# Will this change to a Trainium2 kernel pass its check?

The kernel runs 3 model parts in a row (mamba780, stable3, mt5d) on the 8 cores of one Trainium2 chip. It is written with Tile and Bass and kept as a source tree under src/, which a build step joins into one file. The check builds it, runs it in the instruction-level simulator with the race detector on, and compares the outputs with a reference. The source before the change passes.

## The change

~~~diff
--- a/src/mamba780/intake.py
+++ b/src/mamba780/intake.py
@@ -7,13 +7,14 @@
 def load(kit):
     nc, ins, m = kit.nc, kit.ins, {}
     rows = lambda name: ins["mamba780_" + name][:, :].rearrange("(p k) n -> p k n", k=KD)
-    m["x"] = kit.stream.fetch("m.x", [128, D], ins["mamba780_x"][:, :], BF16)
-    m["w_z"] = kit.stream.fetch("m.w_z", [128, KD, MINE], rows("w_z"), BF16)
+    m["x"] = kit.sbuf("m.x", [128, D], BF16)
+    nc.scalar.dma_start(out=m["x"][:], in_=ins["mamba780_x"][:, :])
     pid = kit.pid = nc.sync.partition_id()
+    m["w_val"] = kit.stream.fetch("m.w_val", [128, KD, MINE], rows("w_u")[:, :, ds(pid * MINE, MINE)], BF16)
     m["taps_rows"] = kit.sbuf("m.taps", [TAPS, 640], BF16)
     taps = ins["mamba780_taps"]
     kit.stream.load(m["taps_rows"], (m["taps_rows"][:, :MINE], taps[:, ds(pid * MINE, MINE)]), (m["taps_rows"][:, MINE:], taps[:, 3072:]))
-    m["w_val"] = kit.stream.fetch("m.w_val", [128, KD, MINE], rows("w_u")[:, :, ds(pid * MINE, MINE)], BF16)
+    m["w_z"] = kit.stream.fetch("m.w_z", [128, KD, MINE], rows("w_z"), BF16)
     m["g_a"] = small(kit, "g_a", KD, 0, BF16)
     nc.scalar.dma_start(out=m["g_a"][:], in_=ins["mamba780_g_a"][:].rearrange("(p k) -> p k", k=KD))
     m["w_dt"] = kit.sbuf("m.w_dt", [128, KD, H], BF16)
--- a/src/mt5d/ffn.py
+++ b/src/mt5d/ffn.py
@@ -17,9 +17,9 @@
     nc.vector.tensor_tensor(out=g1[:], in0=ps[:, 2:, :], in1=roots, op=ALU.mult)
     d["hid"] = kit.sbuf("d.hid", [128, 2, T], BF16)
     nc.vector.scalar_tensor_tensor(out=d["hid"][:], in0=g3[:], scalar=0.5, in1=g1[:], op0=ALU.mult, op1=ALU.mult)
-def send_hidden(kit, d):
+def send_hidden(kit, d, *more):
     d["every"] = kit.sbuf("d.all", [128, 8, 2 * T], BF16)
-    gather(kit, (d["every"][:], d["hid"][:].rearrange("p i t -> p (i t)"), "R p c -> S p R c"))
+    gather(kit, (d["every"][:], d["hid"][:].rearrange("p i t -> p (i t)"), "R p c -> S p R c"), *more)
 def down(kit, d):
     every = d["every"]
     ps = kit.bank(1, "d_down", [T, OUT])
--- a/src/mt5d/memory.py
+++ b/src/mt5d/memory.py
@@ -21,7 +21,7 @@
 def values(kit, d, r):
     if r == 0:
         d["vm"] = kit.sbuf("d.vm", [128, RT, MINE], BF16)
-    ps = kit.bank((3, 6, 7)[r % 3], f"vm_ps{r}", [128, MINE])
+    ps = kit.bank(2 + r % 2, f"vm_ps{r}", [128, MINE])
     over_k(kit, ps[:], [d["memT"][:, k, 128 * r : 128 * r + 128] for k in range(KD)], [d["w_cv"][:, k, :] for k in range(KD)])
     (kit.nc.vector.tensor_copy if r % 2 else kit.nc.scalar.copy)(d["vm"][:, r, :], ps[:])
 
--- a/src/mt5d/plan.py
+++ b/src/mt5d/plan.py
@@ -1,4 +1,4 @@
-from src.common.plan import ACTS, CONST, KT0, KT1, KT2, V0, WIN
+from src.common.plan import ACTS, CONST, KT0, KT1, KT2, V0, V1, WIN
 _A = ACTS + 23328
 SBUF = {
     "d.mem": (KT0 + 20480, 7680),
@@ -31,8 +31,8 @@
     **{f"d.g{i}": (WIN + 17472 + 768 * i, 768) for i in range(4)},
     "d.junk": (WIN + 20544, 768),
     "d.R": (WIN + 21312, 384),
-    "d.all": (ACTS, 3072),
-    "d.all2": (ACTS + 3072, 3072),
+    "d.all": (V1, 3072),
+    "d.all2": (V1 + 3072, 3072),
     "d.small": (_A, 512),
     "d.gain_rows": (ACTS + 19936, 1536),
 }
--- a/src/schedule.py
+++ b/src/schedule.py
@@ -9,9 +9,7 @@
 def start(kit, m, s):
     m.update(intake.load(kit))
     intake.load_out(kit, m)
-    loads.pieces(kit, s, "k", 0, 1)
-    loads.projection(kit, s, "q")
-    loads.pieces(kit, s, "k", 1, 2)
+    loads.pieces(kit, s, "k", 0, 2)
 def mamba780(kit, m, s, d, y0):
     qkv.window(kit, s, 0)
     warm_bank(kit, 2, 12)
@@ -22,14 +20,14 @@
     intake.steps_row(kit, m)
     project.steps(kit, m)
     decay.steps(kit, m)
-    project.gates(kit, m)
+    project.channels(kit, m, project.LINKS, 2)
     intake.taps(kit, m)
-    project.channels(kit, m, project.LINKS, 2)
+    project.channels(kit, m, project.VALUES, 3)
     project.tapped(kit, m, project.LINKS, 2)
     decay.decays(kit, m)
+    decay.fades(kit, m)
+    project.gates(kit, m)
     project.gated(kit, m)
-    decay.fades(kit, m)
-    project.channels(kit, m, project.VALUES, 3)
     intake.scalars(kit, m)
     decay.links(kit, m)
     project.tapped(kit, m, project.VALUES, 3)
@@ -49,7 +47,7 @@
     keys.units(kit, s, 8, 16, banks=WIDE)
 def stable3(kit, s, d, y0):
     kit.stream.hold(norm.normed(kit, s, y0))
-    for name in "kv":
+    for name in "qkv":
         loads.projection(kit, s, name)
     loads.pieces(kit, s, "k", 4, 12)
     norm.residual(kit, s, y0)
@@ -61,10 +59,11 @@
     qkv.project(kit, s, "v")
     qkv.fresh(kit, s)
     attention(kit, s, d, y0)
-    warm_bank(kit, 4, 20)
+    warm_bank(kit, 4, 6)
     stable_out.output(kit, s, 0)
     gather(kit, stable_out.send_y(kit, s, 0))
-    stable_out.output(kit, s, 1)
+    memory.keys(kit, d, 0)
+    memory.keys(kit, d, 1)
 def attention(kit, s, d, y0):
     for name in ("S", "G", "P", "pn", "dg"):
         s[name] = {}
@@ -74,8 +73,6 @@
     scores.softmax(kit, s, 0)
     keys.units(kit, s, 20, 32)
     loads.pieces(kit, s, "v", 0, 4)
-    mt5d_loads.memory(kit, d)
-    mt5d_loads.heads(kit, d, "ck", "cv")
     loads.pieces(kit, s, "v", 4, 8)
     scores.scores(kit, s, 1)
     values.spread(kit, s, 0)
@@ -91,19 +88,17 @@
     values.summed(kit, s, 0)
     mt5d_loads.heads(kit, d, "q", "k", "v", "cq")
     mt5d_loads.hidden(kit, d)
+    mt5d_loads.memory(kit, d)
+    mt5d_loads.heads(kit, d, "ck", "cv")
     mt5d_loads.outward(kit, d, "o")
     mt5d_loads.outward(kit, d, "co")
     mt5d_loads.down(kit, d)
     out.store(kit, y0[:, :1536])
     values.spread(kit, s, 2)
-    memory.transposed(kit, d)
-    memory.keys(kit, d, 0)
-    memory.keys(kit, d, 1)
     values.summed(kit, s, 1)
-    for r in range(5):
-        memory.values(kit, d, r)
     values.summed(kit, s, 2)
     stable_out.gather_mix(kit, s)
+    memory.transposed(kit, d)
 def mt5d(kit, s, d):
     y1 = s["every0"][:].rearrange("p r c -> p (r c)")
     stream.turned(kit, d, y1, "g_a")
@@ -116,11 +111,12 @@
     warm_bank(kit, 1, 12)
     selfattn.softmax(kit, d)
     selfattn.mixed(kit, d)
-    stream.send_heads(kit, d, "d.all", stable_out.send_y(kit, s, 1))
-    warm_bank(kit, 2, 20)
+    stream.send_heads(kit, d, "d.all")
+    for r in range(5):
+        memory.values(kit, d, r)
+    warm_bank(kit, 4, 4)
     stream.add_heads(kit, d, d["w_o"])
-    for part in range(2):
-        stable_out.store(kit, s, part)
+    stable_out.store(kit, s, 0)
     warm_bank(kit, 2, 3)
     stream.turned(kit, d, stream.copied(kit, d), "g_c")
     stream.roots(kit, d, stream.halves(d))
@@ -129,7 +125,8 @@
     warm_bank(kit, 3, 2)
     cross.attend(kit, d)
     stream.send_heads(kit, d, "d.all2")
-    warm_bank(kit, 2, 20)
+    stable_out.output(kit, s, 1)
+    warm_bank(kit, 2, 6)
     stream.add_heads(kit, d, d["w_co"])
     warm_bank(kit, 2, 4)
     stream.turned(kit, d, stream.copied(kit, d), "g_m")
@@ -138,9 +135,10 @@
     ffn.project(kit, d)
     stream.roots_row(kit, d)
     ffn.hidden(kit, d)
-    ffn.send_hidden(kit, d)
-    warm_bank(kit, 2, 20)
+    ffn.send_hidden(kit, d, stable_out.send_y(kit, s, 1))
+    warm_bank(kit, 2, 14)
     ffn.down(kit, d)
+    stable_out.store(kit, s, 1)
     ffn.finish(kit, d)
 def run(kit):
     m, s, d = {}, {"raw_k": {}, "raw_v": {}, "kT": {}, "ps": {}, "win": {}}, {"w_down": {}}
~~~

## Review

The diff moves d.all and d.all2 from ACTS to V1, moves loads, and reorders calls in src/schedule.py. This first look reads lines 1-80 of the schedule before the change: which calls stand around the moved calls there?

~~~text
$ cat -n src/schedule.py | sed -n '1,80p'
1	from src.common.consts import late_consts
2	from src.common.exchange import gather
3	from src.common.matmul import warm_bank
4	from src.common.types import BF16, ORDERED
5	from src.mamba780 import decay, intake, mix, out, project
6	from src.mt5d import cross, ffn, loads as mt5d_loads, memory, selfattn, stream
7	from src.stable3 import keys, loads, norm, out as stable_out, qkv, scores, values
8	WIDE = (4, 5, 6, 7)
9	def start(kit, m, s):
10	    m.update(intake.load(kit))
11	    intake.load_out(kit, m)
12	    loads.pieces(kit, s, "k", 0, 1)
13	    loads.projection(kit, s, "q")
14	    loads.pieces(kit, s, "k", 1, 2)
15	def mamba780(kit, m, s, d, y0):
16	    qkv.window(kit, s, 0)
17	    warm_bank(kit, 2, 12)
18	    intake.normed(kit, m)
19	    loads.vectors(kit, s)
20	    mt5d_loads.gains(kit, d)
21	    warm_bank(kit, 6, 4)
22	    intake.steps_row(kit, m)
23	    project.steps(kit, m)
24	    decay.steps(kit, m)
25	    project.gates(kit, m)
26	    intake.taps(kit, m)
27	    project.channels(kit, m, project.LINKS, 2)
28	    project.tapped(kit, m, project.LINKS, 2)
29	    decay.decays(kit, m)
30	    project.gated(kit, m)
31	    decay.fades(kit, m)
32	    project.channels(kit, m, project.VALUES, 3)
33	    intake.scalars(kit, m)
34	    decay.links(kit, m)
35	    project.tapped(kit, m, project.VALUES, 3)
36	    decay.values(kit, m)
37	    mix.mixed(kit, m)
38	    out.gather_mix(kit, m)
39	    late_consts(kit)
40	    qkv.window(kit, s, 1)
41	    qkv.window(kit, s, 2)
42	    keys.units(kit, s, 0, 8, banks=WIDE)
43	    step = out.output(kit, m)
44	    kit.stream.hold(step)
45	    loads.pieces(kit, s, "k", 2, 4)
46	    out.gather_y(kit, m, y0)
47	    norm.scalars(kit, s)
48	    mt5d_loads.gain_columns(kit, d)
49	    keys.units(kit, s, 8, 16, banks=WIDE)
50	def stable3(kit, s, d, y0):
51	    kit.stream.hold(norm.normed(kit, s, y0))
52	    for name in "kv":
53	        loads.projection(kit, s, name)
54	    loads.pieces(kit, s, "k", 4, 12)
55	    norm.residual(kit, s, y0)
56	    qkv.project(kit, s, "q")
57	    qkv.turned(kit, s, "q")
58	    qkv.project(kit, s, "k")
59	    qkv.queries(kit, s)
60	    qkv.turned(kit, s, "k")
61	    qkv.project(kit, s, "v")
62	    qkv.fresh(kit, s)
63	    attention(kit, s, d, y0)
64	    warm_bank(kit, 4, 20)
65	    stable_out.output(kit, s, 0)
66	    gather(kit, stable_out.send_y(kit, s, 0))
67	    stable_out.output(kit, s, 1)
68	def attention(kit, s, d, y0):
69	    for name in ("S", "G", "P", "pn", "dg"):
70	        s[name] = {}
71	    s["mixT"] = kit.sbuf("s.mixT", [80, 4, 96], BF16)
72	    keys.units(kit, s, 16, 20)
73	    scores.scores(kit, s, 0)
74	    scores.softmax(kit, s, 0)
75	    keys.units(kit, s, 20, 32)
76	    loads.pieces(kit, s, "v", 0, 4)
77	    mt5d_loads.memory(kit, d)
78	    mt5d_loads.heads(kit, d, "ck", "cv")
79	    loads.pieces(kit, s, "v", 4, 8)
80	    scores.scores(kit, s, 1)
~~~

The schedule before the change runs stable_out.output part 1 at line 67, before mt5d; the change moves it behind send_heads of d.all2. Lines 1-80 do not show mt5d. The diff places d.all and d.all2 at V1: which tiles does src/ place at V1 or at an offset from it, and at which address is V1?

~~~text
$ grep -rnE '\b(V1|V0|V2|KT0|KT1|KT2|ACTS|WIN|CONST)\b' src
src/stable3/plan.py:1:from src.common.plan import ACTS, CONST, KT0, KT1, KT2, V0, V1, V2, WIN
src/stable3/plan.py:3:_A = ACTS + 6880
src/stable3/plan.py:5:    "s.kT0": (KT0, 32768),
src/stable3/plan.py:6:    "s.kT1": (KT1, 32768),
src/stable3/plan.py:7:    "s.kT2": (KT2, 32768),
src/stable3/plan.py:8:    "s.w_q": (KT2, 12800),
src/stable3/plan.py:9:    "s.w_k": (KT2 + 12800, 12800),
src/stable3/plan.py:10:    "s.xn": (KT2 + 25600, 3072),
src/stable3/plan.py:11:    "s.hT": (KT2 + 28672, 3840),
src/stable3/plan.py:12:    **{f"s.k{i}": (V1 + PIECE * i, PIECE) for i in range(4)},
src/stable3/plan.py:13:    **{f"s.k{4 + i}": (V0 + PIECE * i, PIECE) for i in range(4)},
src/stable3/plan.py:14:    **{f"s.k{8 + i}": (V2 + PIECE * i, PIECE) for i in range(4)},
src/stable3/plan.py:15:    "s.w_v": (V1, 12800),
src/stable3/plan.py:16:    **{f"s.win{i}": (WIN + 8256 * i, 8256) for i in range(3)},
src/stable3/plan.py:17:    **{f"s.v{4 * i + q}": (at + PIECE * q, PIECE) for i, at in enumerate((V0, V1, V2)) for q in range(4)},
src/stable3/plan.py:18:    "s.w_next": (KT0, 6144),
src/stable3/plan.py:19:    "s.w_rest": (KT0 + 6144, 14336),
src/stable3/plan.py:20:    "s.all": (ACTS, 6144),
src/stable3/plan.py:22:    "s.every1": (V2, 3584),
src/stable3/plan.py:31:    "s.diag0": (CONST + 3808, 256),
src/stable3/plan.py:32:    "s.diag1": (ACTS + 17472, 256),
src/stable3/plan.py:33:    "s.diag2": (ACTS + 23840, 256),
src/mamba780/plan.py:1:from src.common.plan import ACTS, KT0, KT1, V2
src/mamba780/plan.py:2:_B = KT1 + 9216
src/mamba780/plan.py:4:    "m.w_pg": (KT0, 6144),
src/mamba780/plan.py:5:    "m.w_val": (KT0 + 6144, 9216),
src/mamba780/plan.py:6:    "m.w_z": (KT0 + 15360, 9216),
src/mamba780/plan.py:7:    "m.diags": (KT0 + 24576, 5120),
src/mamba780/plan.py:8:    "m.tanh": (KT0 + 29696, 1536),
src/mamba780/plan.py:9:    "m.tanh2": (KT0 + 31232, 1536),
src/mamba780/plan.py:10:    "m.u2": (KT1, 1280),
src/mamba780/plan.py:11:    "m.gate2": (KT1 + 1280, 1536),
src/mamba780/plan.py:12:    "m.vdt": (KT1 + 2816, 768),
src/mamba780/plan.py:13:    "m.w_dt": (KT1 + 3584, 160),
src/mamba780/plan.py:14:    "m.taps": (KT1 + 3744, 1280),
src/mamba780/plan.py:15:    "m.u": (KT1 + 5024, 1312),
src/mamba780/plan.py:16:    "m.skips": (KT1 + 6336, 768),
src/mamba780/plan.py:17:    "m.g_rows": (KT1 + 7104, 256),
src/mamba780/plan.py:18:    "m.row": (KT1 + 7360, 32),
src/mamba780/plan.py:19:    "m.skip": (KT1 + 7392, 32),
(87 lines in all)
~~~

V1 carries s.k0 to s.k3, s.w_v and s.v4 to s.v7 (stable3 plan lines 12, 15, 17), s.every1 sits at V2 and s.all at ACTS; the address of V1 was outside the printed lines. That s.all spans 6144 bytes at the old place of d.all matters. What lies at line 21 and after, and where in ACTS are the output tiles?

~~~text
$ cat -n src/stable3/plan.py | sed -n '1,75p'
1	from src.common.plan import ACTS, CONST, KT0, KT1, KT2, V0, V1, V2, WIN
2	PIECE = 5120
3	_A = ACTS + 6880
4	SBUF = {
5	    "s.kT0": (KT0, 32768),
6	    "s.kT1": (KT1, 32768),
7	    "s.kT2": (KT2, 32768),
8	    "s.w_q": (KT2, 12800),
9	    "s.w_k": (KT2 + 12800, 12800),
10	    "s.xn": (KT2 + 25600, 3072),
11	    "s.hT": (KT2 + 28672, 3840),
12	    **{f"s.k{i}": (V1 + PIECE * i, PIECE) for i in range(4)},
13	    **{f"s.k{4 + i}": (V0 + PIECE * i, PIECE) for i in range(4)},
14	    **{f"s.k{8 + i}": (V2 + PIECE * i, PIECE) for i in range(4)},
15	    "s.w_v": (V1, 12800),
16	    **{f"s.win{i}": (WIN + 8256 * i, 8256) for i in range(3)},
17	    **{f"s.v{4 * i + q}": (at + PIECE * q, PIECE) for i, at in enumerate((V0, V1, V2)) for q in range(4)},
18	    "s.w_next": (KT0, 6144),
19	    "s.w_rest": (KT0 + 6144, 14336),
20	    "s.all": (ACTS, 6144),
21	    "s.y0": (_A, 5120),
22	    "s.every1": (V2, 3584),
23	    "s.q": (_A + 5120, 640),
24	    "s.k": (_A + 5760, 640),
25	    "s.v": (_A + 6400, 640),
26	    "s.knT": (_A + 7040, 768),
27	    "s.vn": (_A + 7808, 480),
28	    "s.turn": (_A + 8288, 768),
29	    "s.raw": (_A + 9056, 512),
30	    "s.p": (_A + 9568, 1024),
31	    "s.diag0": (CONST + 3808, 256),
32	    "s.diag1": (ACTS + 17472, 256),
33	    "s.diag2": (ACTS + 23840, 256),
34	    "s.o": (_A + 10848, 160),
35	    "s.mixT": (_A + 11008, 768),
36	    "s.res": (_A + 11776, 640),
37	    "s.y0_": (_A + 12416, 192),
38	    "s.y1_": (_A + 12608, 448),
39	    "s.every0": (_A + 13056, 1536),
40	    "s.rows": (_A + 14592, 1024),
41	    "s.turn_row": (_A + 15616, 64),
42	    "s.small": (_A + 15680, 768),
43	}
~~~

The grep gave ACTS for s.all and V2 for s.every1, and the moved stable_out calls in the schedule come from src/stable3/out.py. Which tiles do output, send_y, gather_mix and store read or write, and on which engines?

~~~text
$ cat -n src/stable3/out.py | sed -n '1,60p'
1	from src.common.exchange import gather
2	from src.common.matmul import over_k
3	from src.common.types import ALU, BF16
4	from src.stable3.config import NEXT, REST, B, E, H
5	def gather_mix(kit, s):
6	    s["all"] = kit.sbuf("s.all", [E, 8, H, B], BF16)
7	    gather(kit, (s["all"][:].rearrange("e r h b -> e r (h b)"), s["mixT"][:].rearrange("e h b -> e (h b)"), "R p c -> S p R c"))
8	def output(kit, s, part):
9	    name, width, at = (("w_next", NEXT, 0), ("w_rest", REST, NEXT))[part]
10	    every, w = s["all"], s[name]
11	    ps = kit.bank(2 + part, f"y1_ps{part}", [B, width])
12	    last = over_k(kit, ps[:], [every[:, k // H, k % H, :] for k in range(32)], [w[:, k, :] for k in range(32)])
13	    y = s[f"y{part}"] = kit.sbuf(f"s.y{part}_", [B, width], BF16)
14	    kit.nc.vector.tensor_tensor(out=y[:], in0=ps[:], in1=s["res"][:, at : at + width], op=ALU.add)
15	    return last
16	def send_y(kit, s, part):
17	    s[f"every{part}"] = kit.sbuf(f"s.every{part}", [B, 8, (NEXT, REST)[part]], BF16)
18	    return s[f"every{part}"][:], s[f"y{part}"][:], "R p c -> S p R c"
19	def store(kit, s, part):
20	    lo, width = ((0, NEXT), (8 * NEXT, REST))[part]
21	    kit.nc.sync.dma_start(out=kit.outs[1][:, lo : lo + 8 * width], in_=s[f"every{part}"][:].rearrange("p r c -> p (r c)"))
~~~

Stable3 plan lines 3, 19, 20, 36, 38: s.all is ACTS to ACTS + 6144, s.res ACTS + 18656 to + 19296, s.y1_ ACTS + 19488 to + 19936, s.w_rest KT0 + 6144 to + 20480; out.py line 11 takes a bank of 2 + part. Output 1 now reads the first, second and fourth late and writes s.y1_ late: which mt5d tiles lie on those bytes or on V1?

~~~text
$ cat -n src/mt5d/plan.py | sed -n '1,70p'
1	from src.common.plan import ACTS, CONST, KT0, KT1, KT2, V0, WIN
2	_A = ACTS + 23328
3	SBUF = {
4	    "d.mem": (KT0 + 20480, 7680),
5	    "d.memT": (KT1, 7680),
6	    "d.w_ck": (KT0 + 28160, 2304),
7	    "d.w_cv": (KT0 + 30464, 2304),
8	    "d.kmT": (KT1 + 7680, 3840),
9	    "d.vm": (KT1 + 27648, 1920),
10	    "d.w_q": (KT1 + 12288, 2304),
11	    "d.w_k": (KT1 + 14592, 2304),
12	    "d.w_v": (KT1 + 16896, 2304),
13	    "d.w_cq": (KT1 + 19200, 2304),
14	    "d.w_gu": (KT1 + 21504, 6144),
15	    "d.w_o": (KT2, 12288),
16	    "d.w_co": (KT2 + 12288, 12288),
17	    "d.w_down": (V0, 3072),
18	    "d.down": (V0 + 3072, 192),
19	    "d.downs": (V0 + 3264, 1536),
20	        "d.xn": (WIN + 3072, 1536),
21	    "d.hT": (WIN + 4608, 1152),
22	    "d.qT": (WIN + 5760, 576),
23	    "d.kT": (WIN + 6336, 576),
24	    "d.v": (WIN + 6912, 384),
25	    "d.s": (WIN + 7296, 1152),
26	    "d.p": (WIN + 8448, 3840),
27	    "d.pT": (WIN + 12288, 2880),
28	    "d.mixT": (WIN + 15168, 384),
29	    "d.hid": (WIN + 15552, 384),
30	    "d.y": (WIN + 15936, 1536),
31	    **{f"d.g{i}": (WIN + 17472 + 768 * i, 768) for i in range(4)},
32	    "d.junk": (WIN + 20544, 768),
33	    "d.R": (WIN + 21312, 384),
34	    "d.all": (ACTS, 3072),
35	    "d.all2": (ACTS + 3072, 3072),
36	    "d.small": (_A, 512),
37	    "d.gain_rows": (ACTS + 19936, 1536),
38	}
~~~

The mt5d stream module carries send_heads, add_heads, turned and copied, named in the diff with the two gathers. Which tiles and which PSUM banks do they take, and what does send_heads pass to gather without its extra pair?

~~~text
$ cat -n src/mt5d/stream.py | sed -n '1,80p'
1	from src.common.exchange import gather
2	from src.common.matmul import over_k, transposes, warm
3	from src.common.types import ACT, ALU, BF16, F32
4	from src.mt5d.config import EPS, KD, PAIRS, D, T
5	HALF = D // 2
6	def small(kit, name, width, at, dtype=F32):
7	    return kit.sbuf("d.small", [128, width], dtype, part=at)
8	def begin(kit, d, x):
9	    d["x"] = kit.bank(6, "d_stream", [T, 2, 512])[:, :, :HALF]
10	    for i in range(2):
11	        kit.nc.tensor.matmul(d["x"][:, i, :], lhsT=kit.consts.ident[:T, :T], rhs=x[:, HALF * i : HALF * i + HALF], start=True, stop=True)
12	def halves(d, cols=None):
13	    return [d["x"][:, i, :] for i in range(2)]
14	def turned(kit, d, x, gain):
15	    nc = kit.nc
16	    d["hT"] = kit.sbuf("d.hT", [128, KD, T], BF16)
17	    flat = kit.bank(0, "d_x_t", [128, KD, 128], BF16)
18	    cols = x.rearrange("t (p k) -> t k p", k=KD)
19	    d["hT_done"] = transposes(kit, flat[:, :, :], [cols[:, k, :] for k in range(KD)], kit.consts.ident)
20	    for k0, k1 in ((0, 3), (3, KD)):
21	        scale = d[gain][:, k0:k1].unsqueeze(2).to_broadcast([128, k1 - k0, T])
22	        nc.vector.tensor_tensor(out=d["hT"][:, k0:k1, :], in0=flat[:, k0:k1, :T], in1=scale, op=ALU.mult)
23	def roots(kit, d, parts):
24	    nc = kit.nc
25	    ms, rs = small(kit, "ms", 2, 96)[:T, :], small(kit, "rs", 1, 128)[:T, :]
26	    junk = kit.sbuf("d.junk", [T, HALF], BF16)
27	    for i, part in enumerate(parts):
28	        nc.scalar.activation(out=junk[:], in_=part, func=ACT.Square, scale=D**-0.5, accum_out=ms[:, i : i + 1])
29	    nc.gpsimd.tensor_scalar(out=rs, in0=ms[:, 0:1], scalar1=ms[:, 1:2], scalar2=EPS, op0=ALU.add, op1=ALU.add)
30	    nc.gpsimd.tensor_tensor(out=rs, in0=rs, in1=kit.consts.minus_half[:T, :], op=ALU.pow)
31	    d["rs"] = rs
32	def roots_row(kit, d):
33	    ps = kit.bank(5, "d_roots", [128, T])
34	    d["R"] = kit.sbuf("d.R", [128, T], F32)
35	    kit.nc.tensor.matmul(ps[:], lhsT=d["rs"].to_broadcast([T, 128]), rhs=kit.consts.ident32[:T, :T], start=True, stop=True)
36	    kit.nc.scalar.copy(d["R"][:], ps[:])
37	def copied(kit, d):
38	    x = kit.sbuf("d.xn", [T, D], BF16)
39	    for i, part in enumerate(halves(d)):
40	        kit.nc.vector.tensor_copy(x[:, HALF * i : HALF * i + HALF], part)
41	    return x[:]
42	def head_rows(h):
43	    return slice(64 * (h % 2), 64 * (h % 2) + 64), h // 2
44	def across(kit, bank, w, right, width):
45	    ps = kit.bank(bank, f"across{bank}", [128, 2, width])
46	    for slot, (lo, n) in enumerate(((0, 128), (128, 64))):
47	        over_k(kit, ps[:n, slot, :], [w[:, k, lo : lo + n] for k in range(KD)], right)
48	    return ps
49	def split(kit, out, ps, scale=None):
50	    nc, width = kit.nc, ps.shape[2]
51	    if scale is None:
52	        nc.vector.tensor_copy(out[:, 0::2, :], ps[:64, :, :])
53	        nc.scalar.copy(out[:, 1, :], ps[64:, 0, :])
54	    else:
55	        nc.vector.tensor_tensor(out=out[:, 0::2, :], in0=ps[:64, :, :], in1=scale[:64, :].unsqueeze(1).to_broadcast([64, 2, width]), op=ALU.mult)
56	        nc.vector.tensor_tensor(out=out[:, 1, :], in0=ps[64:, 0, :], in1=scale[64:, :], op=ALU.mult)
57	def take(kit, d, out):
58	    d["mixT"] = kit.sbuf("d.mixT", [128, 2, T], BF16)
59	    kit.nc.gpsimd.memset(d["mixT"][64:, 1, :], 0.0)
60	    kit.nc.vector.tensor_copy(d["mixT"][:, 0, :], out[:, 0, :])
61	    kit.nc.scalar.copy(d["mixT"][:64, 1, :], out[:64, 1, :])
62	def send_heads(kit, d, place, *more):
63	    d["every"] = kit.sbuf(place, [128, 8, 2 * T], BF16)
64	    gather(kit, (d["every"][:], d["mixT"][:].rearrange("p s t -> p (s t)"), "R p c -> S p R c"), *more)
65	def add_heads(kit, d, w):
66	    every = d["every"]
67	    left = [every[:, 2 * i, :T] for i in range(PAIRS)] + [every[:64, 2 * i, T:] for i in range(PAIRS)]
68	    for half, out in enumerate(halves(d)):
69	        cols = slice(HALF * half, HALF * half + HALF)
70	        step = over_k(kit, out, left, [w[:, 0, i, cols] for i in range(PAIRS)] + [w[:64, 1, i, cols] for i in range(PAIRS)], first=False)
71	    return step
~~~

The diff hands the pair of send_y to gather inside send_hidden, together with the pair of d.all, and moves the gathers of s.every1. What does gather in src/common/exchange.py do with more than one pair, and with which semaphores and counts?

~~~text
$ cat -n src/common/exchange.py | sed -n '1,80p'
1	ALL = [list(range(8))]
2	def gather(kit, *sends):
3	    with kit.tc.collective(replica_groups=ALL, shared_outs=[every for every, _, _ in sends], sems=len(sends)) as link:
4	        due = [link.remote_dma_broadcast_einops(every, mine, remote_sem=came, repeat=how) for came, (every, mine, how) in zip(link.sems, sends)]
5	        for came, inc, (every, _, _) in zip(link.sems, due, sends):
6	            link.wait_inc(came, inc, acquire=[every])
~~~

Exchange line 3 opens one collective with a semaphore per pair; the plans before the change put d.all2 on bytes of s.all, and the diff moves it to V1 + 3072. Open: V1 bytes of s.v4, collective semaphores when pairs move, and PSUM banks as gates, memory and output 1 move (out.py line 11 takes bank 3). Which bank calls does src/ hold, and how are kit.bank and kit.sbuf defined?

~~~text
$ grep -rnE '(\.|def )bank\(|def (sbuf|warm_bank|warm|hold|fetch|load)\(|banks=|tile_pool|\.release|ORDERED' src
src/stable3/norm.py:9:    flat = kit.bank(5, "affine_t", [128, RUN, 2 * KD // RUN], BF16)
src/stable3/norm.py:14:    turn = kit.bank(4, "turn_ps", [128, 2, TURN])
src/stable3/norm.py:39:        flats.append(kit.bank(third, f"s_x_t{third}", [128, RUN, 128], BF16))
src/stable3/values.py:7:        wide = kit.bank(quarter % 2, f"spread_ps{i}{quarter}", [128, 4, 128])
src/stable3/values.py:21:    out = kit.bank(5, f"o_ps{i}", [128, E])
src/stable3/values.py:35:    flat = kit.bank(4, f"o_t{i}", [E, 1, 128], BF16)
src/stable3/scores.py:6:    out = s["S"][i] = kit.bank(2, f"s_ps{i}", [128, STEPS, CHUNKS])
src/stable3/scores.py:14:    gram = s["G"][i] = kit.bank(4, f"gram_ps{i}", [128, 128])
src/stable3/qkv.py:8:    ps = s["ps"][name] = kit.bank(2 + "qkv".index(name), f"{name}_ps", [B, H, E])
src/stable3/qkv.py:22:    qT = kit.bank(0, "q_t", [E, H, B], BF16)
src/stable3/qkv.py:30:    kT = kit.bank(1, "kn_t", [E, H, B], BF16)
src/stable3/qkv.py:35:    vn = kit.bank(5, "vn_ps", [128, BLOCKS, E])
src/stable3/out.py:11:    ps = kit.bank(2 + part, f"y1_ps{part}", [B, width])
src/stable3/keys.py:11:    flat = kit.bank(bank, f"k_t{n}", [E, 8, 128], BF16)
src/stable3/keys.py:16:def units(kit, s, first, last, engines="vsvsv", banks=(3, 6, 7)):
src/mamba780/mix.py:5:    out = kit.bank(1, "mix_ps", [128, 3, 128])
src/mamba780/mix.py:15:    total = kit.bank(0, "ss_ps", [128, 1])
src/mamba780/intake.py:7:def load(kit):
src/mamba780/intake.py:36:    wide = kit.bank(5, "row_ps", [128, 2 * H])
src/mamba780/intake.py:45:    flat = kit.bank(4, "taps_t", [128, 5, TAPS], BF16)
src/mamba780/intake.py:56:    flat = kit.bank(5, "gain_t", [128, 1, 4], BF16)
src/mamba780/intake.py:60:    wide = kit.bank(4, "skip_ps", [128, 3])
src/mamba780/intake.py:78:        flat = kit.bank(half, f"x_t{half}", [128, 6, 128], BF16)
src/mamba780/decay.py:19:    run_ps = kit.bank(5, "run_ps", [128, H])
src/mamba780/decay.py:23:    wide = kit.bank(4, "run_wide", [128, H, 128])
src/mamba780/decay.py:36:    base = kit.bank(2, "link_ps", [128, 128])
src/mamba780/decay.py:42:    flat = kit.bank(3, "val_t", [128, 3, 128], BF16)
src/mamba780/project.py:8:    m["dt_ps"] = kit.bank(5, "dt_ps", [128, 6])
src/mamba780/project.py:11:    u = kit.bank(bank, f"u_ps{bank}", [128, len(tiles), 128])
src/mamba780/project.py:17:    out = kit.bank(bank, f"tap_ps{bank}", [128, len(tiles), 128])
src/mamba780/project.py:25:    z = m["z_ps"] = kit.bank(0, "z_ps", [128, 3, 128])
src/mamba780/out.py:14:    y_ps = kit.bank(3, "y_ps", [128, OUT])
src/schedule.py:4:from src.common.types import BF16, ORDERED
src/schedule.py:42:    keys.units(kit, s, 0, 8, banks=WIDE)
src/schedule.py:49:    keys.units(kit, s, 8, 16, banks=WIDE)
src/schedule.py:147:    with kit.tc.manual_schedule(engines=ORDERED):
src/common/kit.py:10:    def sbuf(self, name, shape, dtype, part=0):
src/common/kit.py:12:    def bank(self, number, name, shape, *dtype):
src/common/kit.py:13:        return self.arena.bank(number, name, shape, *dtype)
src/common/arena.py:13:        self.bytes = stack.enter_context(tc.tile_pool(name="arena", bufs=1))
(68 lines in all)
~~~

Exchange lines 3 to 6 do not show what guards remote writes into shared_outs nor how the semaphores of a collective are chosen and reused. Where in the libraries is collective defined and where is shared_outs handled?

~~~text
$ grep -rnE 'def collective|shared_outs|def wait_inc|def remote_dma_broadcast_einops|class .*[Cc]ollective' lib/concourse
(library or docs, not printed)
~~~

The bank grep gave line 13 of src/common/arena.py, which opens the pool named arena; memory and cross banks fell outside 40 lines. How does the arena place tiles that share bytes or a bank, and does it refuse a stale read?

~~~text
$ cat -n src/common/arena.py | sed -n '1,60p'
1	from math import prod
2	from src.common.types import F32, PSUM, SIZE
3	BANK = 2048
4	SBUF_BYTES = 212_800
5	class Arena:
6	    def __init__(self, tc, stack, *plans):
7	        self.plan = {}
8	        for plan in plans:
9	            for name, (at, size) in plan.items():
10	                assert name not in self.plan, name
11	                assert at % 32 == 0 and at + size <= SBUF_BYTES, (name, at, size)
12	                self.plan[name] = (at, size)
13	        self.bytes = stack.enter_context(tc.tile_pool(name="arena", bufs=1))
14	        self.banks = stack.enter_context(tc.tile_pool(name="banks", bufs=1, space=PSUM))
15	    def sbuf(self, name, shape, dtype, part=0):
16	        at, size = self.plan[name]
17	        need = prod(shape[1:]) * SIZE[dtype]
18	        assert part + need <= size, (name, part, need, size)
19	        return self.bytes.tile(list(shape), dtype, name=name.replace(".", "_"), offset=at + part)
20	    def bank(self, number, name, shape, dtype=F32):
21	        assert prod(shape[1:]) * SIZE[dtype] <= BANK * (8 - number), (name, shape)
22	        return self.banks.tile(list(shape), dtype, name=name, offset=number * BANK)
~~~

The library grep pointed to tile.py: the collective class at line 603, its example at 671, shared_outs at 692 and wait_inc at 727. How do those lines assign the semaphores of a collective with one or two pairs?

~~~text
$ cat -n lib/concourse/tile.py | sed -n '603,682p'
(library or docs, not printed)
~~~

Arena lines 19 and 22 pass offsets and state no stale-read rule. Open: gates now follow both channels calls and fades; which banks and tiles do gates, channels, tapped and gated share?

~~~text
$ cat -n src/mamba780/project.py | sed -n '1,60p'
1	from src.common.matmul import over_k
2	from src.common.pointwise import silu2
3	from src.common.types import BF16, F32
4	from src.mamba780.config import KD, TAPS
5	PUT, GET = 3, 4
6	LINKS, VALUES = (PUT, GET), (0, 1, 2)
7	def steps(kit, m):
8	    m["dt_ps"] = kit.bank(5, "dt_ps", [128, 6])
9	    over_k(kit, m["dt_ps"][:], [m["hT"][:, k, :] for k in range(KD)], [m["w_dt"][:, k, :] for k in range(KD)])
10	def channels(kit, m, tiles, bank):
11	    u = kit.bank(bank, f"u_ps{bank}", [128, len(tiles), 128])
12	    for at, i in enumerate(tiles):
13	        w, lo = (m["w_pg"], 128 * at) if i >= PUT else (m["w_val"], 128 * i)
14	        over_k(kit, u[:, at, :], [w[:, k, lo : lo + 128] for k in range(KD)], [m["hT"][:, k, :] for k in range(KD)])
15	    kit.nc.scalar.copy(m["u"][:, tiles[0] : tiles[-1] + 1, TAPS - 1 :], u[:])
16	def tapped(kit, m, tiles, bank):
17	    out = kit.bank(bank, f"tap_ps{bank}", [128, len(tiles), 128])
18	    for at, i in enumerate(tiles):
19	        over_k(kit, out[:, at, :], [m["taps"][:, i, j, :] for j in range(TAPS)], [m["u"][:, i, j : j + 128] for j in range(TAPS)])
20	    if "u2" not in m:
21	        m["u2"] = kit.sbuf("m.u2", [128, 5, 128], BF16)
22	    tmp = kit.sbuf("m.tanh", [128, 3, 128], F32)[:, : len(tiles), :]
23	    silu2(kit, m["u2"][:, tiles[0] : tiles[-1] + 1, :], out[:], tmp)
24	def gates(kit, m):
25	    z = m["z_ps"] = kit.bank(0, "z_ps", [128, 3, 128])
26	    for i in range(3):
27	        over_k(kit, z[:, i, :], [m["w_z"][:, k, 128 * i : 128 * i + 128] for k in range(KD)], [m["hT"][:, k, :] for k in range(KD)])
28	def gated(kit, m):
29	    m["gate2"] = kit.sbuf("m.gate2", [128, 3, 128], F32)
30	    tmp = kit.sbuf("m.tanh2", [128, 3, 128], F32)
31	    silu2(kit, m["gate2"][:], m["z_ps"][:], tmp[:])
~~~

Project lines 10 to 31 showed gates on bank 0, channels and tapped on the given bank, separate m.tanh and m.tanh2. They did not show where m["u"] is made, which stays open since channels now precedes intake.taps. Also open are the banks of memory, selfattn and cross, and the tile pool's own release rule.

## Verdict

1. The change moves d.all and d.all2 to V1, delays output 1 and its gather, and moves memory, gates and loads.
2. Late output 1 reads s.all (ACTS to +6144), s.w_rest and s.res and writes s.y1_ (+19488 to +19936). The old d.all and d.all2 shared the bytes of s.all; the diff moves both to V1 (stable3 plan 19-38, mt5d plan 4-37). d.gain_rows starts at +19936, d.mem at KT0 + 20480, both after these ranges.
3. V1 held s.v4 and s.v5, V2 holds s.every1 over s.v8. The values calls stand before gather_mix and the y1 gather in the schedule.
4. Semaphores: the first send_heads drops to one pair, send_hidden rises to two; each pair has its slot and wait_inc (exchange 3-6).
5. Banks: output 1 takes bank 3, memory.values 2 and 3, the d_stream tile banks 6 and 7. The banks of cross, selfattn and memory.keys were not read: open, likely drained at those points.
6. Mamba: z_ps on bank 0 is apart from banks 2 and 3; w_z and w_val are disjoint. Whether m["u"] exists before intake.taps is open, likely made earlier.
7. The heaviest risk, s.all against d.all, is closed by the move. Likely the kernel passes.

Forecast: passes.

## The check

~~~text
tile_stack_mamba780_stable3_mt5d.py: 37 modules, 1248 lines
Relative error of output 0 in the simulator: 3.911e-03
Relative error of output 1 in the simulator: 4.921e-03
Relative error of output 2 in the simulator: 7.563e-03
1 passed
~~~

## What the pass rests on

The check passed with relative errors 3.911e-03, 4.921e-03 and 7.563e-03, so the prediction held. s.all at ACTS is read by the late output 1. How does the tile pool treat a tile placed by offset over one whose later reads are still to come?

~~~text
$ grep -rnE 'waiting for tile slot|offset=.*(overlap|slot|release)|overlap.*(release|offset)|last (use|access|read).*(tile|slot)|potentially conflicting' lib/concourse
(library or docs, not printed)
~~~

Where do the docs say when a tile is released, and what an allocation over a live tile does?

~~~text
$ grep -rnE '[Rr]elease[ds]? .*(last|after|when)|waits? for .*(tile|slot).*releas|overlapping.*(tile|live|alloc)|tile slot' docs
(library or docs, not printed)
~~~

The SBUF tiles of the plans come from one pool, named arena (arena.py 13 and 19). The question for this patch: what comes of d.all back at ACTS, on the bytes of s.all, while output 1 reads s.all later?

The placement of d.all at V1 keeps it off s.all at ACTS. Output 1 now reads s.all after send_heads into d.all2. With d.all at ACTS, the first send_heads would take bytes of s.all before these reads. Its tile would wait for the release of s.all, which follows the matmuls of output 1; those stand on the tensor engine behind add_heads, which reads d.all. That closes a cycle, so the scheduler should likely find a deadlock at the build.

~~~diff
--- a/src/mt5d/plan.py
+++ b/src/mt5d/plan.py
@@ -31,7 +31,7 @@
     **{f"d.g{i}": (WIN + 17472 + 768 * i, 768) for i in range(4)},
     "d.junk": (WIN + 20544, 768),
     "d.R": (WIN + 21312, 384),
-    "d.all": (V1, 3072),
+    "d.all": (ACTS, 3072),
     "d.all2": (V1 + 3072, 3072),
     "d.small": (_A, 512),
     "d.gain_rows": (ACTS + 19936, 1536),
~~~

Deadlock: Tile's scheduler likely refuses the build, with the tile d_all waiting for the slot of s_all, whose last reads by output 1 are queued behind add_heads.

~~~text
tile_stack_mamba780_stable3_mt5d.py: 37 modules, 1248 lines
E   concourse.bass_interp.DeadlockException: Deadlock detected!
E   Tile d_all_2815 (needed by I-2816, InstRemoteDMABroadcastHostgenTriggerAnt from src/common/exchange.py:3) is waiting for a slot of tag 'offset=188608 bytes=3072 bufs=1 align_bytes=32' of pool 'arena' (bufs=1); live tiles on the bytes of that tag's free slots: s_all_2574.
E   If tiles on the same bytes must be live at the same time, give one of them other bytes, for example with offset= or a larger ring window.
Core 0 deadlocked waiting for tile slot d_all_2815 (space=SB, bytes=393216, tag=Some("offset=188608 bytes=3072 bufs=1 align_bytes=32_arena_95")) in I-2816
(cores stuck: [0]; every core's waits and its program are in check.log)
1 failed
~~~

## Why

In src/schedule.py the change moves stable_out.output for part 1, which reads s.all at ACTS, behind both stream.send_heads calls; src/mt5d/plan.py moves d.all from ACTS to V1. The changed kernel passed. With d.all alone put back at ACTS, Tile's scheduler reported a deadlock at the build: d_all waited for a slot while s_all was live on its bytes. In the call order, output 1 stands behind the first add_heads, which reads d.all; the message does not print that part of the circle. The runs do not isolate d.all2's move, the two-pair gather, the bank choices or the mamba780 reordering.

In these versions, d.all on the bytes of s.all passed where output 1 came before the first send_heads and failed where it came after, while d.all at V1 passed with output 1 after.

Read before the verdict: src/schedule.py:1-80, src/stable3/plan.py:1-75, src/stable3/out.py:1-60, src/mt5d/plan.py:1-70, src/mt5d/stream.py:1-80, src/common/exchange.py:1-80, src/common/arena.py:1-60, lib/concourse/tile.py:603-682, src/mamba780/project.py:1-60.
